# Will this change to a Trainium2 kernel pass its check?

The kernel runs 3 model parts in a row (fastc, vitl, phimoe) on the 8 cores of one Trainium2 chip. It is written with Tile and Bass and kept as a source tree under src/, which a build step joins into one file. The check builds it, runs it in the instruction-level simulator with the race detector on, and compares the outputs with a reference. The source before the change passes.

## The change

~~~diff
--- a/src/vitl/last.py
+++ b/src/vitl/last.py
@@ -20,16 +20,21 @@
         dve.wait(pe.did(last))
         kept = dve.did(nc.vector.tensor_scalar(h.last_x[:, :], x, h.flag[:, 0:1], None, ALU.mult))
         own.up(1)
-        pe.wait(hid)
-        share = m.arena.bank(6)[:, 128:384]
-        for k in range(8):
-            for j in range(4):
-                last = nc.tensor.matmul(share[:, ROWS * k : ROWS * k + ROWS], lhsT=v.down[0][:, j, k:1024:8], rhs=h.last_hid[:, j, :], start=j == 0, stop=j == 3)
-        dve.wait(pe.did(last), kept)
+        share, ended = m.arena.bank(6)[:, 128:384], []
+        def second():
+            pe.wait(hid)
+            for k in range(8):
+                for j in range(4):
+                    last = nc.tensor.matmul(share[:, ROWS * k : ROWS * k + ROWS], lhsT=v.down[0][:, j, k:1024:8], rhs=h.last_hid[:, j, :], start=j == 0, stop=j == 3)
+                    if k < 7 or j < 3:
+                        yield
+            ended.append(pe.did(last))
+        own.up(4, between=second())
+        dve.wait(*ended, kept)
         made = dve.did(nc.vector.scalar_tensor_tensor(h.share[:, :], share, 1 / SLOPE, h.last_x[:, :], ALU.mult, ALU.add))
-        done.at(pe.now(), v.xb, h.ident32, v.down[0], h.last_hid, m.arena.pairs[3])
+        done.at(ended[0], v.xb, h.ident32, v.down[0], h.last_hid, m.arena.pairs[3])
         done.at(hid, h.last_hid, v.b_up, m.arena.pairs[3])
         done.at(made, h.last_x, h.flag, h.share, m.arena.pairs[3])
-        own.up(15)
+        own.up(11)
         own.end()
 
--- a/src/vitl/mlp.py
+++ b/src/vitl/mlp.py
@@ -13,7 +13,7 @@
     def use(self, tick, *tensors):
         for t in tensors:
             self.used[tick[0], id(t)] = tick, t
-    def up(self, n, hT={}):
+    def up(self, n, hT={}, between=iter(())):
         m, v, nc = self.m, self.v, self.m.nc
         for t in range(self.t, self.t + n):
             b, w = self.banks.take(), v.up[t // 8]
@@ -21,6 +21,7 @@
             for i, k in enumerate(in_turn(8)):
                 m.pe.wait(hT.get(k))
                 last = nc.tensor.matmul(ps, lhsT=w[:, k, t % 8 * 128 : t % 8 * 128 + 128], rhs=v.hT[:, k, :], start=i == 0, stop=i == 7)
+                next(between, None)
             ready = m.pe.did(last)
             m.act.wait(ready)
             self.made[t] = m.act.did(nc.scalar.activation(out=v.hid[t // 8][:, t % 8, :], in_=ps, func=ACT.Silu, scale=SLOPE, bias=v.b_up[:, t : t + 1]))
~~~

## Review

The change interleaves the matmuls of the second product in src/vitl/last.py with the up-projection matmuls of src/vitl/mlp.py through a generator. What does the whole of src/vitl/last.py hold, and which banks, waits and release records surround the changed lines?

~~~text
$ cat -n src/vitl/last.py | sed -n '1,60p'
1	from src.common.engines import section
2	from src.common.names import ACT, ALU
3	from src.phimoe.config import LAST, ROWS
4	from src.vitl.config import SLOPE
5	def last_mlp(m, v, h, own):
6	    nc, pe, act, dve, rows = m.nc, m.pe, m.act, m.dve, slice(LAST, LAST + ROWS)
7	    with section(m, "vl_last") as done:
8	        own.begin(done)
9	        ps = [m.arena.bank(6)[:, ROWS * j : ROWS * j + ROWS] for j in range(4)]
10	        for j in range(4):
11	            for k in range(8):
12	                last = nc.tensor.matmul(ps[j], lhsT=v.up[0][:, k, 128 * j : 128 * j + 128], rhs=h.last_got[:, k, :], start=k == 0, stop=k == 7)
13	        act.wait(pe.did(last))
14	        for j in range(4):
15	            hid = act.did(nc.scalar.activation(out=h.last_hid[:, j, :], in_=ps[j], func=ACT.Silu, scale=SLOPE, bias=v.b_up[:, j : j + 1]))
16	        done.at(pe.now(), h.last_got, v.up[0])
17	        x = m.arena.bank(7)[:, 0:256]
18	        for k in range(8):
19	            last = nc.tensor.transpose(x[:, ROWS * k : ROWS * k + ROWS], v.xb[rows, k:1024:8], h.ident32[rows, rows])
20	        dve.wait(pe.did(last))
21	        kept = dve.did(nc.vector.tensor_scalar(h.last_x[:, :], x, h.flag[:, 0:1], None, ALU.mult))
22	        own.up(1)
23	        pe.wait(hid)
24	        share = m.arena.bank(6)[:, 128:384]
25	        for k in range(8):
26	            for j in range(4):
27	                last = nc.tensor.matmul(share[:, ROWS * k : ROWS * k + ROWS], lhsT=v.down[0][:, j, k:1024:8], rhs=h.last_hid[:, j, :], start=j == 0, stop=j == 3)
28	        dve.wait(pe.did(last), kept)
29	        made = dve.did(nc.vector.scalar_tensor_tensor(h.share[:, :], share, 1 / SLOPE, h.last_x[:, :], ALU.mult, ALU.add))
30	        done.at(pe.now(), v.xb, h.ident32, v.down[0], h.last_hid, m.arena.pairs[3])
31	        done.at(hid, h.last_hid, v.b_up, m.arena.pairs[3])
32	        done.at(made, h.last_x, h.flag, h.share, m.arena.pairs[3])
33	        own.up(15)
34	        own.end()
~~~

Those lines show that share sits in bank 6 at columns 128 to 384, x in bank 7, and that own.up(1) came between. What does src/vitl/mlp.py show of banks.take, begin, end, used and the wait on the bank?

~~~text
$ cat -n src/vitl/mlp.py | sed -n '1,80p'
1	from src.common.engines import Banks, section
2	from src.common.names import ACT, ALU
3	from src.common.norms import in_turn
4	from src.vitl.config import PIECES, SLOPE
5	class Own:
6	    def __init__(self, m, v):
7	        self.m, self.v, self.t, self.piece, self.k = m, v, 0, 0, 0
8	    def begin(self, done, banks=(0, 1, 2, 3)):
9	        self.done, self.banks, self.made, self.used = done, Banks(self.m, banks), {}, {}
10	    def end(self):
11	        for tick, tensor in self.used.values():
12	            self.done.at(tick, tensor)
13	    def use(self, tick, *tensors):
14	        for t in tensors:
15	            self.used[tick[0], id(t)] = tick, t
16	    def up(self, n, hT={}):
17	        m, v, nc = self.m, self.v, self.m.nc
18	        for t in range(self.t, self.t + n):
19	            b, w = self.banks.take(), v.up[t // 8]
20	            ps = m.arena.bank(b)[:, 0:128]
21	            for i, k in enumerate(in_turn(8)):
22	                m.pe.wait(hT.get(k))
23	                last = nc.tensor.matmul(ps, lhsT=w[:, k, t % 8 * 128 : t % 8 * 128 + 128], rhs=v.hT[:, k, :], start=i == 0, stop=i == 7)
24	            ready = m.pe.did(last)
25	            m.act.wait(ready)
26	            self.made[t] = m.act.did(nc.scalar.activation(out=v.hid[t // 8][:, t % 8, :], in_=ps, func=ACT.Silu, scale=SLOPE, bias=v.b_up[:, t : t + 1]))
27	            self.banks.give(b, self.made[t])
28	            self.use(ready, w, v.hT, m.arena.pairs[b // 2])
29	            self.use(self.made[t], v.hid[t // 8], v.b_up, m.arena.pairs[b // 2])
30	        self.t += n
31	    def down(self, n):
32	        m, v, nc = self.m, self.v, self.m.nc
33	        for i in range(n):
34	            (first, width, b), k = PIECES[self.piece], self.k
35	            ps, pair = m.arena.bank(b)[:, 0:width], m.arena.pairs[b // 2]
36	            m.pe.wait(self.made.get(k), None if k else self.banks.free.get(b))
37	            last = nc.tensor.matmul(ps, lhsT=v.hid[k // 8][:, k % 8, :], rhs=v.down[k // 8][:, k % 8, first : first + width], start=k == 0, stop=k == 31)
38	            self.k = (k + 1) % 32
39	            if k % 8 == 7 or i == n - 1:
40	                ready = m.pe.did(last)
41	                self.use(ready, v.hid[k // 8], v.down[k // 8], pair)
42	            if k == 31:
43	                m.dve.wait(ready)
44	                y1 = v.y1[self.piece]
45	                made = m.dve.did(nc.vector.scalar_tensor_tensor(y1[:, :], ps, 1 / SLOPE, v.xb[:, first : first + width], ALU.mult, ALU.add))
46	                self.use(made, y1, v.xb, pair)
47	                self.piece += 1
48	def rest(m, v, own, n):
49	    with section(m, "vl_rest") as done:
50	        own.begin(done)
51	        own.down(n)
52	        own.end()
~~~

The diff puts next(between, None) after each matmul of up, and those lines take pe.did(last) only after the loop, so ended's did can come before ready's did, though on a later matmul. Hazards: count order at did, hid wait, bank sharing, released records. Where are did, wait, now, Banks and section defined?

~~~text
$ grep -rnE 'def |^class ' src/common/engines.py
2:class Line:
3:    def __init__(self, sem, engine):
5:    def did(self, ins):
9:    def wait(self, *ticks):
17:    def now(self):
19:class Done:
20:    def __init__(self):
22:    def at(self, tick, *tensors):
26:def section(m, name):
40:def whole(t):
42:class Banks:
43:    def __init__(self, m, banks):
45:    def take(self):
50:    def give(self, b, tick):
~~~

The list shows Line with did at line 5, wait at line 9 and now at line 17, Done, section and Banks. What does did do to the instruction it gets and to the count, and what does wait compare against?

~~~text
$ cat -n src/common/engines.py | sed -n '1,60p'
1	from contextlib import contextmanager
2	class Line:
3	    def __init__(self, sem, engine):
4	        self.engine, self.sem, self.n, self.seen = engine, sem, 0, {}
5	    def did(self, ins):
6	        ins.then_inc(self.sem, 1)
7	        self.n += 1
8	        return self, self.n
9	    def wait(self, *ticks):
10	        for tick in ticks:
11	            if tick is None:
12	                continue
13	            line, n = tick
14	            if self.seen.get(line, 0) < n:
15	                self.engine.wait_ge(line.sem, n)
16	                self.seen[line] = n
17	    def now(self):
18	        return self, self.n
19	class Done:
20	    def __init__(self):
21	        self.pe, self.act, self.dve, self.pool, self.more = [], [], [], [], {}
22	    def at(self, tick, *tensors):
23	        line, n = tick
24	        self.more.setdefault((line.sem, n), []).extend(tensors)
25	@contextmanager
26	def section(m, name):
27	    lines = {"pe": m.pe, "act": m.act, "dve": m.dve, "pool": m.pool}
28	    for line in lines.values():
29	        line.n, line.seen = 0, {}
30	    done, table = Done(), {}
31	    with m.tc.tile_critical(name=name, done=table):
32	        yield done
33	        for key, line in lines.items():
34	            tensors = getattr(done, key)
35	            assert line.n > 0 or not tensors, (name, key)
36	            if line.n:
37	                table.setdefault((line.sem, line.n), []).extend(whole(t) for t in tensors)
38	        for key, tensors in done.more.items():
39	            table.setdefault(key, []).extend(whole(t) for t in tensors)
40	def whole(t):
41	    return t[(slice(None),) * len(t.shape)]
42	class Banks:
43	    def __init__(self, m, banks):
44	        self.m, self.banks, self.turn, self.free = m, banks, 0, {}
45	    def take(self):
46	        b = self.banks[self.turn % len(self.banks)]
47	        self.turn += 1
48	        self.m.pe.wait(self.free.get(b))
49	        return b
50	    def give(self, b, tick):
51	        self.free[b] = tick
~~~

The lines show did attaches the increment to the given instruction and numbers ticks by call order, so the last share matmul gets a lower number than the up matmul that precedes it. Which lines of docs/ speak of the race detector, of how semaphore increments order instructions, and of matmul completion order on the tensor engine?

~~~text
$ grep -rnE '[Rr]ace|then_inc|in order|in-order' docs
(library or docs, not printed)
~~~

The docs/ grep named docs/SKILL.md line 168, pointing to 02-tile.md. Which lines of that page cover critical sections and their done table?

~~~text
$ grep -rnE 'tile_critical|Critical sections|done=|done table' docs/trainium-docs/programming-models/02-tile.md
(library or docs, not printed)
~~~

The grep showed that 02-tile.md lines 116 to 160 describe sections, that waits among a body's own instructions are not Tile's to add, and that several keys on a tile must all be reached. What does that passage say of increments listed out of order, and of refusal?

~~~text
$ cat -n docs/trainium-docs/programming-models/02-tile.md | sed -n '116,172p'
(library or docs, not printed)
~~~

Lines 116 to 172 of 02-tile.md showed that the body orders its own instructions, that under done= Tile makes body instructions wait for earlier work on their tensors but not for one another, and that a listed tile must truly be finished at its value; none refuses increments numbered out of order. Who calls up, begin, last_mlp and Own across src/, and with which counts and banks?

~~~text
$ grep -rnE '\.up\(|\.begin\(|last_mlp|Own\(|def in_turn|own\.down\(|rest\(' src
src/vitl/last.py:5:def last_mlp(m, v, h, own):
src/vitl/last.py:8:        own.begin(done)
src/vitl/last.py:22:        own.up(1)
src/vitl/last.py:33:        own.up(15)
src/vitl/mlp.py:48:def rest(m, v, own, n):
src/vitl/mlp.py:50:        own.begin(done)
src/vitl/mlp.py:51:        own.down(n)
src/vitl/project.py:53:        own.begin(done, (0, 1, 3))
src/vitl/project.py:54:        own.up(12, dict(enumerate(ticks)))
src/schedule.py:21:from src.vitl.last import last_mlp
src/schedule.py:68:    own = Own(m, v)
src/schedule.py:73:        last_mlp(m, v, h, own)
src/schedule.py:91:        rest(m, v, own, 32 - own.k)
src/schedule.py:94:        rest(m, v, own, 64)
src/common/consts.py:23:    def make_rest(self, m, done):
src/common/norms.py:49:def in_turn(tiles, alone=False):
src/phimoe/rows.py:15:    own.up(1)
src/phimoe/rows.py:25:    own.up(2)
src/phimoe/rows.py:34:    own.up(1)
src/phimoe/rows.py:35:    own.down(6)
src/phimoe/rows.py:43:    own.down(42)
src/phimoe/attend.py:21:    own.down(4)
src/phimoe/attend.py:49:    own.down(4)
src/phimoe/attend.py:61:        own.begin(done)
src/phimoe/attend.py:64:        own.down(18)
src/phimoe/qkv.py:20:    own.down(6)
src/phimoe/qkv.py:29:    own.down(4)
src/fastc/start.py:19:def load_rest(m, f, done, stream):
src/fastc/start.py:57:        load_rest(m, f, done, stream)
src/fastc/start.py:63:        m.const.make_rest(m, done)
~~~

The grep showed up(12) at src/vitl/project.py line 54 is on banks 0, 1, 3, and last_mlp is called at src/schedule.py line 73 with Own made at line 68. The same grep named in_turn at src/common/norms.py line 49. How many values does in_turn(8) yield, which sets the number of next calls per tile?

~~~text
$ cat -n src/common/norms.py | sed -n '44,62p'
44	        first = self.apply(m, 0, x0, eps, root)
45	        self.part(m, 1, 0, x1, t1)
46	        return [first, self.apply(m, 1, x1, eps)]
47	    def own(self):
48	        return [self.stats, self.mv, self.rstd]
49	def in_turn(tiles, alone=False):
50	    half = tiles // 2
51	    return list(range(tiles)) if alone else [k for j in range(half) for k in (half + j, j)]
52	class Turner:
53	    def __init__(self, m, done, home, rows, p=None):
54	        self.m, self.done, self.home, self.rows, self.p, self.free = m, done, home, rows, p or slice(0, 128), {}
55	        self.pitch = self.p.stop - self.p.start
56	    def flip(self, src, tiles, xn=None, first=6):
57	        m, half, ticks = self.m, tiles // 2, []
58	        for i in range(2):
59	            m.pe.wait(*(xn if xn and isinstance(xn[0], tuple) else (xn,)), self.free.get(first + i))
60	            for j in range(half):
61	                to = m.arena.bank16(first + i)[:, j * self.pitch : (j + 1) * self.pitch]
62	                t = m.nc.tensor.transpose(to, src(i * half + j), m.const.ident[self.p, self.p])
~~~

in_turn(8) at norms.py lines 49 to 51 gives 8 values, so 4 tiles make 32 next calls for 32 share matmuls; own.t starts at 12, so the tiles are 13 to 16. Which docs/ lines speak of a semaphore race or of the race detector?

~~~text
$ grep -rnE 'SemaphoreRace|semaphore race|RaceCondition|race detect' docs/trainium-docs
(library or docs, not printed)
~~~

The docs grep pointed to 02-psum.md lines 189 and 206. What do those lines say of unordered bank access and interleaved accumulation?

~~~text
$ cat -n docs/trainium-docs/memories/02-psum.md | sed -n '150,210p'
(library or docs, not printed)
~~~

02-psum.md line 210 said that matmuls complete in program order, with a caveat for different PE tiles, and line 206 that unordered accesses of two engines to one bank and 32-partition quadrant are reported. On the count, engines.py lines 5 to 8 number the ticks by call order. Does the check report the unordered read of bank 6?

## Verdict

1. The change spreads the 32 share matmuls over four up tiles: in_turn(8) (norms.py 49 to 51) gives 8 steps per tile, so the 32nd next ends the generator and fills ended.
2. Before, last.py line 28 took pe.did(last) directly behind the last share matmul, with no later did on an earlier matmul, so the DVE wait covered line 27.
3. Now next follows the final up matmul of tile 16. The generator issues the last share matmul and calls did on it; then up calls did on the earlier up matmul. Line.did (engines.py 5 to 8) numbers by call order. PE ticks: line 13 gives 1, line 20 gives 2, tile 12 gives 3, tiles 13 to 15 give 4 to 6, ended is 7, ready is 8.
4. The up matmul is issued first and, by 02-psum.md line 210 (with its caveat for different PE tiles), completes first, so it brings the count to 7 and the share matmul to 8. The DVE wait for 7 passes while the last share matmul may still write bank 6. Tile makes no instruction of the section wait for another one of it. This weighs most and fires as a data race.
5. The done key ended[0] also releases v.down[0] and h.last_hid one increment early.
6. Closed: share has bank 6 and up has banks 0 to 3 (mlp.py 8), so groups do not mix; pe.wait(hid) still precedes share and hid's tick comes from activations issued before it, so no cycle; increments come from PE in order, so no semaphore race; 1+4+11 tiles equal 1+15.

Forecast: data race.

## The check

~~~text
tile_stack_fastc_vitl_phimoe.py: 39 modules, 2026 lines
E   concourse.bass_interp.WorkerRaceCondition: Worker process crashed during simulation: 1 (exit code 1), 2 (exit code 1), 3 (exit code 1), 4 (exit code 1), 5 (exit code 1), 6 (exit code 1), 7 (exit code 1), 8 (exit code 1)
E   Worker 1 raised bass_rust.PsumBankConflict: PSUM bank conflict (core 0): DVE READ(banks67) and the earlier PE WRITE(banks67) both use PSUM bank 6, partitions 0-31, and nothing orders them: the earlier instruction is PE instruction #1516 and engine DVE is only synchronized with PE instructions through #1515. Two engines may not access one 2048-byte PSUM bank within the same 32-partition quadrant at the same time, reads included and whether or not their bytes overlap (here partitions 0-127 on PE and 0-127 on DVE): the bank is one single-ported RAM per partition and the hardware does not arbitrate. On trn2 the NEFF runs to completion and NRT reports TRAINIUM_NC_ERROR_TYPE_PSUM_COLLISION (NRT_EXEC_COMPLETED_WITH_ERR, code 1004), a colliding read can return corrupted data and a colliding Activation or DVE write is mostly dropped; measured for every pairing of a PE write, an Activation read or write and a DVE read or write in one block, clean across quadrants and across banks. Order the two with a semaphore wait, or put them on different banks. (neuron-cc's scheduler fences such pairs,
E   Prior Instruction I-4454 :  PE Matmult out=[dt.float32@banks67_set+352:[[1024, 128], [1, 32]]] in=[dt.bfloat16@timed_kernel/ph_last_hid_236_set+96:[[128, 128], [1, 32]], dt.bfloat16@timed_kernel/vl_down0_215_set+3079:[[8192, 128], [8, 128]]] start_tensor_calc=False stop_tensor_calc=True tile_size=(128, 128) tile_position=(0, 0)  update:S[did_pe]++1 layer=timed_kernel
E   Current Instruction I-4459 : DVE TensorScalarPtr wait:S[did_dve]>=284 out=[dt.bfloat16@timed_kernel/ph_share_238_set:[[256, 128], [1, 256]]] in=[dt.float32@banks67_set+128:[[1024, 128], [1, 256]], 0.5875440658049353, dt.float32@timed_kernel/ph_last_x_237_set:[[256, 128], [1, 256]]] op0=AluOpType.mult reverse0=False op1=AluOpType.add reverse1=False apply_transpose=False is_tensor_scalar_addr=False is_scalar_tensor_tensor=True is_tensor_tensor_scan=False negate_second_output=False  update:S[did_dve]++1 layer=timed_kernel
E   Prior WRITE AP: PhysicalAccessPattern(ap=[[1024, 128], [1, 32]], offset=352, dtype=dt.float32, dynamic_ap_info=None, memref='banks67', memsetref='banks67_set', shape_register=None, bass_ap=None)
E   Current READ AP: PhysicalAccessPattern(ap=[[1024, 128], [1, 256]], offset=128, dtype=dt.float32, dynamic_ap_info=None, memref='banks67', memsetref='banks67_set', shape_register=None, bass_ap=None)
E   Prior Instruction Traceback:
E     File "test_sim_stack_fastc_vitl_phimoe.py", line 1161, in test_tile_stack_fastc_vitl_phimoe
E       _rtest()
E     File "test_sim_stack_fastc_vitl_phimoe.py", line 867, in test_tile_stack_fastc_vitl_phimoe
E       _ret = tile_stack_fastc_vitl_phimoe_kernel(tc, ins, outs)
E     File "src/main.py:12, in tile_stack_fastc_vitl_phimoe_kernel
E       schedule__run(common_machine__Machine(tc, ins, outs))
E     File "src/schedule.py:109, in schedule__run
E       schedule__phimoe(m, v, h, schedule__vitl(m, f, v, h, stream, y0_all))
E     File "src/schedule.py:73, in schedule__vitl
E       vitl_last__last_mlp(m, v, h, own)
E     File "src/vitl/last.py:32, in vitl_last__last_mlp
E       own.up(4, between=second())
E     File "src/vitl/mlp.py:24, in up
E       next(between, None)
E     File "src/vitl/last.py:28, in second
E       last = nc.tensor.matmul(share[:, phimoe_config__ROWS * k : phimoe_config__ROWS * k + phimoe_config__ROWS], lhsT=v.down[0][:, j, k:1024:8], rhs=h.last_hid[:, j, :], start=j == 0, stop=j == 3)
E   Current Instruction Traceback:
E     File "test_sim_stack_fastc_vitl_phimoe.py", line 1161, in test_tile_stack_fastc_vitl_phimoe
E       _rtest()
E     File "test_sim_stack_fastc_vitl_phimoe.py", line 867, in test_tile_stack_fastc_vitl_phimoe
E       _ret = tile_stack_fastc_vitl_phimoe_kernel(tc, ins, outs)
E     File "src/main.py:12, in tile_stack_fastc_vitl_phimoe_kernel
E       schedule__run(common_machine__Machine(tc, ins, outs))
E     File "src/schedule.py:109, in schedule__run
E       schedule__phimoe(m, v, h, schedule__vitl(m, f, v, h, stream, y0_all))
E     File "src/schedule.py:73, in schedule__vitl
E       vitl_last__last_mlp(m, v, h, own)
E     File "src/vitl/last.py:34, in vitl_last__last_mlp
E       made = dve.did(nc.vector.scalar_tensor_tensor(h.share[:, :], share, 1 / vitl_config__SLOPE, h.last_x[:, :], common_names__ALU.mult, common_names__ALU.add))
E   (The other workers' errors are in this exception's `raised`, and on stderr.)
1 failed
~~~

## Finding the cause

The message answers the last question: DVE is synchronized with PE through instruction 1515, and the write at bank 6 column 352 is instruction 1516, so the wait met the increment of the matmul before it. This patch is to find out whether ticks taken in issue order pass the check.

The message names the DVE read of bank 6 in scalar_tensor_tensor of src/vitl/last.py and the last share matmul as unordered. In src/vitl/mlp.py the added next(between, None) follows the last up matmul of tile 16 and issues the last share matmul, whose pe.did runs within the generator and takes PE tick 7 of the section. Then ready = m.pe.did(last) attaches tick 8 to the up matmul, which was issued earlier. Line.did in src/common/engines.py numbers ticks by call order, while the increments come in issue order: the up matmul raises the count to 7 and releases DVE before the share matmul ends. The line that set it off is next(between, None) standing between the matmul and its did.

~~~diff
--- a/src/vitl/mlp.py
+++ b/src/vitl/mlp.py
@@ -21,8 +21,9 @@
             for i, k in enumerate(in_turn(8)):
                 m.pe.wait(hT.get(k))
                 last = nc.tensor.matmul(ps, lhsT=w[:, k, t % 8 * 128 : t % 8 * 128 + 128], rhs=v.hT[:, k, :], start=i == 0, stop=i == 7)
+                if i == 7:
+                    ready = m.pe.did(last)
                 next(between, None)
-            ready = m.pe.did(last)
             m.act.wait(ready)
             self.made[t] = m.act.did(nc.scalar.activation(out=v.hid[t // 8][:, t % 8, :], in_=ps, func=ACT.Silu, scale=SLOPE, bias=v.b_up[:, t : t + 1]))
             self.banks.give(b, self.made[t])
~~~

The check likely passes: the up matmul of tile 16 takes PE tick 7 and the share matmul takes tick 8 in issue order, DVE waits for 8, and the matmuls stay interleaved in the order that the change chose.

~~~text
tile_stack_fastc_vitl_phimoe.py: 39 modules, 2027 lines
Relative error of output 0 in the simulator: 3.701e-03
Relative error of output 1 in the simulator: 4.550e-03
Relative error of output 2 in the simulator: 5.669e-03
1 passed
~~~

The fix was run again with one part left out at a time (lines of the changed kernel):
- src/vitl/mlp.py:24: needed; without it: E   NameError: name 'ready' is not defined
- src/vitl/mlp.py:25: needed; without it: E   AssertionError: I-3814: 2 semaphore updates (did_pe, did_pe) on one instruction; bass accepts 1. The compiler would reject did_pe. Put did_pe on a later instruction.

## Why

In the changed src/vitl/mlp.py, next(between, None) stood between tile 16's last up matmul and that matmul's did. The generator in src/vitl/last.py therefore issued the last share matmul and called its did first. Line.did in src/common/engines.py numbers ticks by call order, so the share matmul got the lower number, although the earlier-issued up matmul raised did_pe to it. The DVE wait on ended thus did not cover the last share write in bank 6. The run raised PsumBankConflict: DVE was synchronized with PE only through instruction 1515, while the write was 1516. Calling the up matmul's did before next passed. The runs do not isolate the early done key for ended[0]. In this section, PE ticks numbered in issue order held before the change and in the passing version; reversing two of them failed.

Read before the verdict: src/vitl/last.py:1-60, src/vitl/mlp.py:1-80, src/common/engines.py:1-60, docs/trainium-docs/programming-models/02-tile.md:116-172, src/common/norms.py:44-62, docs/trainium-docs/memories/02-psum.md:150-210.
